# Will this change to a Trainium2 kernel pass its check?

The kernel runs 3 model parts in a row (dcn, ernie, nllbd) on the 8 cores of one Trainium2 chip. It is written with Tile and Bass and kept as a source tree under src/, which a build step joins into one file. The check builds it, runs it in the instruction-level simulator with the race detector on, and compares the outputs with a reference. The source before the change passes.

## The change

~~~diff
--- a/src/common/exchange.py
+++ b/src/common/exchange.py
@@ -41,16 +41,8 @@
         self._full(plan, len(distances) * each, [landing], late)
     def gather_half(self, *pieces, late=3000):
         each = self._each(4 * len(pieces))
-        slots = [self.free.pop(0) for p in range(4)]
-        for arm in self.tc.SwitchCoreId(POOL, n=NODE):
-            rank = arm.logical % 8
-            moves = [(2 * p + rank % 2, dst(rank // 2), src, each) for p in range(4) for dst, src in pieces]
-            routes = [Route(arm, to) for to, *_ in moves]
-            engines = share([r.mask & self.engines for r in routes], [m[3] for m in moves])
-            self.c.remote_dma_fused([r.transfer(m[1], m[2], e, slots[rank // 2]) for r, m, e in zip(routes, moves, engines)], local_sem=self.sent)
-        for p in range(4):
-            self.c.wait_inc(slots[p], len(pieces) * each, acquire=[dst(p) for dst, _ in pieces], expected_ns=late)
-        self.reads += 4 * len(pieces) * each
+        plan = lambda rank: [(2 * p + rank % 2, dst(rank // 2), src, each) for p in range(4) for dst, src in pieces]
+        self._full(plan, 4 * len(pieces) * each, [dst(p) for p in range(4) for dst, _ in pieces], late)
     def finish(self):
         self.c.wait_inc(self.sent, self.reads, block_collective=True)
     def scatter(self, plan, count, landing, late=3500):
--- a/src/common/stream.py
+++ b/src/common/stream.py
@@ -2,7 +2,7 @@
 from concourse import mybir
 from src.common.spmd import span
 SLOT = 4 * 1024
-PIECE, FAST, CALM, SLOW, SEMS = 2048, 12, 5, 3, 17
+PIECE, FAST, CALM, SLOW, SEMS = 2048, 9, 5, 3, 13
 def pieces(dst, src):
     rows, width = dst.shape[1], 2 * math.prod(dst.shape[2:])
     n = max(1, PIECE // width)
--- a/src/dcn/cross.py
+++ b/src/dcn/cross.py
@@ -12,13 +12,14 @@
         x = k[f"dcn.x{i}{'op'[peer]}"]
         project(k, self.acc, range(c.KT), [(w, 0, x, c.KT)], first=not peer, last=bool(peer))
         k.stream.release(f"dcn.c{i}.{peer}")
-    def finish(self):
+    def finish(self, seen=lambda *_: None):
         k, i, acc, nc = self.k, self.i, self.acc, self.k.nc
         first, xo = k["dcn.x0o"], k[f"dcn.x{i}o"]
         out, tmp = k.new(f"dcn.x{i + 1}o"), k.new("dcn.tmp")
         for m in range(c.KT):
             bias = k.dcn_vec.col(f"c{i}", m)
             nc.vector.scalar_tensor_tensor(tmp[:, m, :], acc(m), bias, first[:, m, :], op0=ALU.add, op1=ALU.mult)
+            seen(xo[:, m, :], tmp[:, m, :])
         nc.vector.tensor_tensor(out[:], tmp[:], xo[:], op=ALU.add)
         if i < 2:
             k.exchange.swap([(k[f"dcn.x{i + 1}p"][:], out[:])])
--- a/src/dcn/load.py
+++ b/src/dcn/load.py
@@ -14,11 +14,14 @@
     v = {n: k.ins[f"dcn_b_{n}"] for n in ("c0", "c1", "c2", "d2", "d3", "n")}
     v |= {"g": k.ins["dcn_g_n"], "d1": k.ins["dcn_b_d1"]}
     k.dcn_vec = Vectors(k, "dcn.vec", [(n, [a], a.shape[0] // 128) for n, a in v.items()], engine)
-def turn(k, h):
+def turn(k, h, banks):
     tiles, out = [k[f"dcn.n{i}"] for i in range(3)], k.new(("dcn.x0o", "dcn.x0p")[h])
-    pt = k.arena.bank(4 + h, (128, c.KT, c.ROWS), BF16, name="turn")
-    for kt in range(c.KT):
-        for t, (n, at, *_) in zip(tiles, c.row_tiles(0)):
-            k.nc.tensor.transpose(pt[:, kt, at : at + n], t[:, h, kt :: c.KT], k.ident[:n, :n])
-    (k.nc.scalar.copy if h else k.nc.vector.tensor_copy)(out[:], pt[:])
+    n = c.KT // 2
+    pts = [k.arena.bank(b, (128, n, c.ROWS), BF16, name="turn") for b in banks]
+    for t, (rows, at, *_) in zip(tiles, c.row_tiles(0)):
+        for kt in range(c.KT):
+            to = pts[kt // n][:, kt % n, at : at + rows]
+            k.nc.tensor.transpose(to, t[:, h, kt :: c.KT], k.ident[:rows, :rows])
+    for i, copy in enumerate((k.nc.vector.tensor_copy, k.nc.scalar.copy)):
+        copy(out[:, n * i : n * (i + 1)], pts[i][:])
 
--- a/src/dcn/norm.py
+++ b/src/dcn/norm.py
@@ -4,15 +4,21 @@
 ALU = mybir.AluOpType
 ACT = mybir.ActivationFunctionType
 HALVES = (slice(0, c.KT // 2), slice(c.KT // 2, c.KT))
-def center(k, bank):
-    nc, x = k.nc, k["dcn.x3o"]
-    own, send, cen, sq = (k.new("dcn." + n) for n in ("stat.o", "stat.s", "cen", "sq"))
-    ps = norms.column_sums(k, bank, [x[:]], c.ROWS)
-    nc.scalar.activation(own[:, 0, :], ps[:], ACT.Identity, scale=-1.0 / c.HALF)
-    for blocks in HALVES:
-        nc.vector.tensor_tensor(cen[:, blocks], x[:, blocks], norms.over(own[:, 0, :], c.KT // 2), op=ALU.add)
-        nc.scalar.activation(sq[:, blocks], cen[:, blocks], ACT.Square)
-    nc.scalar.activation(send[:, 0, :], ps[:], ACT.Identity, scale=1.0 / c.HALF)
+class Mean:
+    def __init__(self, k, bank):
+        self.k, self.n, self.sum = k, 0, k.arena.bank(bank, (128, c.ROWS), name="stat")
+    def add(self, *terms):
+        for x in terms:
+            self.n += 1
+            self.k.nc.tensor.matmul(self.sum[:], lhsT=self.k.ones[:], rhs=x, start=self.n == 1, stop=self.n == 2 * c.KT)
+    def center(self):
+        k, nc, x = self.k, self.k.nc, self.k["dcn.x3o"]
+        own, send, cen, sq = (k.new("dcn." + n) for n in ("stat.o", "stat.s", "cen", "sq"))
+        nc.scalar.activation(own[:, 0, :], self.sum[:], ACT.Identity, scale=-1.0 / c.HALF)
+        for blocks in HALVES:
+            nc.vector.tensor_tensor(cen[:, blocks], x[:, blocks], norms.over(own[:, 0, :], c.KT // 2), op=ALU.add)
+            nc.scalar.activation(sq[:, blocks], cen[:, blocks], ACT.Square)
+        nc.scalar.activation(send[:, 0, :], self.sum[:], ACT.Identity, scale=1.0 / c.HALF)
 def variance(k, bank):
     ps = norms.column_sums(k, bank, [k["dcn.sq"][:]], c.ROWS)
     own, send = k["dcn.stat.o"], k["dcn.stat.s"]
@@ -22,9 +28,11 @@
 def finish(k):
     nc, cen = k.nc, k["dcn.cen"]
     both, r, t = k.new("dcn.small"), k.new("dcn.r"), k.new("dcn.t")
-    nc.vector.tensor_tensor(both[:, 0:2, :], k["dcn.stat.o"][:], k["dcn.stat.p"][:], op=ALU.add)
+    own, peer = k["dcn.stat.o"], k["dcn.stat.p"]
     d, var, sq = (both[:, i, :] for i in range(3))
-    nc.vector.scalar_tensor_tensor(sq, d, 0.5, d, op0=ALU.mult, op1=ALU.mult)
+    nc.vector.tensor_tensor(d, own[:, 0, :], peer[:, 0, :], op=ALU.add)
+    nc.scalar.activation(sq, d, ACT.Square, scale=0.5**0.5)
+    nc.vector.tensor_tensor(var, own[:, 1, :], peer[:, 1, :], op=ALU.add)
     nc.vector.tensor_tensor(var, var, sq, op=ALU.add)
     norms.rstd(k, sq, var, c.EPS, scale=0.5, out=r[:])
     nc.vector.scalar_tensor_tensor(t[:], norms.over(d, c.KT), -0.5, cen[:], op0=ALU.mult, op1=ALU.add)
--- a/src/ernie/qkv.py
+++ b/src/ernie/qkv.py
@@ -10,6 +10,12 @@
     _scaled(k, 0, k["dcn.yo"][:, :, 64:])
     k.kv_acc = Accumulators(k, [KV], c.TOK, 2)
     _kv(k, 0)
+    k.square_sum = k.arena.bank(STAT, (128, c.TOK), name="stat")
+    _add(k, 0)
+def _add(k, half):
+    for i in range(half * c.KT, (half + 1) * c.KT):
+        x = k["ernie.sq"][:, i, :]
+        k.nc.tensor.matmul(k.square_sum[:], lhsT=k.ones[:], rhs=x, start=i == 0, stop=i == 2 * c.KT - 1)
 def _scaled(k, half, x):
     gx, sq = (k[n][:, half * c.KT : (half + 1) * c.KT, :] for n in ("ernie.gx", "ernie.sq"))
     norms.gain_and_square(k, x, gx, sq, k.ernie_vec.gains("g_a", half * c.KT), busy=half == 1)
@@ -29,12 +35,12 @@
     own, copies, tmp = k.new("ernie.k"), k.new("ernie.qs"), k.new("ernie.rope")
     raw = k.kv_acc.tiles[0][:, 0:1, :]
     nc.scalar.copy(copies[:, 1, 0:1], raw)
-    ps = norms.column_sums(k, STAT, [k["ernie.sq"][:]], c.TOK)
+    _add(k, 1)
     rot = turned(k, copies[:, 1, 0:1], ROT[1])
-    norms.rstd(k, r[:], ps[:], c.EPS, scale=1.0 / (2 * c.HALF), more=[(rs[:], k.root[:])])
+    norms.rstd(k, r[:], k.square_sum[:], c.EPS, scale=1.0 / (2 * c.HALF), more=[(rs[:], k.root[:])])
     ahead = _query(k, 0)
+    nc.vector.tensor_tensor(tab[:], k["ernie.tab"][:], norms.over(rs[:], 2), op=ALU.mult)
     v = values(k, r)
-    nc.vector.tensor_tensor(tab[:], k["ernie.tab"][:], norms.over(rs[:], 2), op=ALU.mult)
     rope(k, own[:], raw, rot, tmp[:, 1, :, 0:1])
     k.stream.release("ernie.kv")
     keys, all_v = k["ernie.keys"], k["ernie.v"]
--- a/src/schedule.py
+++ b/src/schedule.py
@@ -49,17 +49,17 @@
         for name in landing:
             k.new(name)
         shared = [k[n][:] for n in landing] + [k.y0[:, :], k.y1[:, :]]
+        load.vectors(k, nc.scalar)
         me, other = Core(nc.sync), Core(nc.scalar)
         x = load.tiles(k)
         load.fetch(k, x, 0, me, nc.sync)
         load.fetch(k, x, 1, other, nc.scalar)
-        load.vectors(k, nc.scalar)
         k.pipes = Pipes(tc)
         k.stream = Stream(tc, k.arena.sbuf_pool, k.arena.where["ring"], RING, nc.sync)
         dcn = dcn_plan.loads(ins, me)
         k.stream.follow(dcn)
         consts.build(k)
-        k.exchange = stack.enter_context(Exchange(tc, sems=29, shared=shared))
+        k.exchange = stack.enter_context(Exchange(tc, sems=26, shared=shared))
         norms.load_tables(k)
         stages(k, me, other)
 def stages(k, me, other):
@@ -67,6 +67,8 @@
         first_layer(k, me, other)
         early, late = ernie_config.EARLY, ernie_config.LATE
         qkv.own(k)
+        ernie_tables.build(k, 6)
+        warm.spin(k, 7, 20)
         qkv.peer(k)
         dcn_out.send(k, [4, 6, 7])
         k.nllbd_vec.cast(5)
@@ -99,10 +101,10 @@
             next(work, None)
 def first_layer(k, me, other):
     nc = k.nc
-    warm.spin(k, 7, 24)
-    load.turn(k, 0)
-    load.turn(k, 1)
-    both(cross.Layer(k, 0, [0, 1]), lambda: k.dcn_vec.cast(6))
+    warm.spin(k, 7, 28)
+    k.dcn_vec.cast(6)
+    load.turn(k, 0, [2, 3])
+    both(cross.Layer(k, 0, [0, 1]), lambda: load.turn(k, 1, [4, 5]))
     d1 = deep.First(k, [2, 3, 4, 5])
     d1.part(0)
     d1.part(1)
@@ -119,12 +121,12 @@
     k.stream.follow(ernie[3:] + nllbd[2:])
     c2 = cross.Layer(k, 2, [0, 1])
     c2.part(0)
-    ernie_tables.build(k, 6)
     c2.part(1)
-    c2.finish()
+    mean = norm.Mean(k, 2)
+    c2.finish(mean.add)
     second, h2 = deep.Own(k, "d2", k["dcn.h1o"], [4, 5], 2), k.new("dcn.h2o")
     second.product(0)
-    norm.center(k, 2)
+    mean.center()
     second.product(1)
     for bank in range(2):
         second.close(bank)
~~~

## Review

The change merges gather_half into _full, lowers the stream semaphores from 17 to 13 and Exchange sems from 29 to 26, and moves PSUM sums and transposes. Question: how do _full and the old gather_half in src/common/exchange.py pick semaphores, count increments and wait?

~~~text
$ cat -n src/common/exchange.py | sed -n '1,80p'
1	from concourse import mybir
2	from src.common.routes import ENGINES, NODE, Route, engines_in, share
3	CHIP = [list(range(8))]
4	POOL = [mybir.EngineType.Pool]
5	WIDE = 0xFFFF
6	class Exchange:
7	    def __init__(self, tc, sems, shared):
8	        self.tc, self.engines = tc, WIDE
9	        self.guard = tc.collective(replica_groups=CHIP, sems=sems, shared_outs=shared)
10	    def __enter__(self):
11	        self.c = self.guard.__enter__()
12	        self.sent, *self.free = self.c.sems
13	        self.reads = 0
14	        return self
15	    def __exit__(self, *args):
16	        return self.guard.__exit__(*args)
17	    def _send(self, slot, plan, done=None):
18	        for arm in self.tc.SwitchCoreId(POOL, n=NODE):
19	            moves = plan(arm.logical % 8)
20	            if not moves:
21	                continue
22	            routes = [Route(arm, to) for to, *_ in moves]
23	            scale = 2 if any(len(engines_in(r.mask)) < ENGINES for r in routes) and len({m[0] for m in moves}) == 1 else 1
24	            engines = share([r.mask & self.engines for r in routes], [m[3] // scale for m in moves])
25	            transfers = [r.transfer(m[1], m[2], e, slot) for r, m, e in zip(routes, moves, engines)]
26	            self.c.remote_dma_fused(transfers, local_sem=done)
27	    def _full(self, plan, used, landing, late):
28	        slot = self.free.pop(0)
29	        self._send(slot, plan, self.sent)
30	        self.c.wait_inc(slot, used, acquire=landing, expected_ns=late)
31	        self.reads += used
32	    def _each(self, n):
33	        return len(engines_in(self.engines)) // n
34	    def swap(self, pairs, late=3000):
35	        each = self._each(len(pairs))
36	        plan = lambda rank: [(rank ^ 1, dst, src, each) for dst, src in pairs]
37	        self._full(plan, each * len(pairs), [d for d, _ in pairs], late)
38	    def die(self, landing, source, distances, late=3000):
39	        each, first = self._each(len(distances)), distances[0]
40	        plan = lambda rank: [(rank ^ q, landing[:, q - first], source(rank, q), each) for q in distances]
41	        self._full(plan, len(distances) * each, [landing], late)
42	    def gather_half(self, *pieces, late=3000):
43	        each = self._each(4 * len(pieces))
44	        slots = [self.free.pop(0) for p in range(4)]
45	        for arm in self.tc.SwitchCoreId(POOL, n=NODE):
46	            rank = arm.logical % 8
47	            moves = [(2 * p + rank % 2, dst(rank // 2), src, each) for p in range(4) for dst, src in pieces]
48	            routes = [Route(arm, to) for to, *_ in moves]
49	            engines = share([r.mask & self.engines for r in routes], [m[3] for m in moves])
50	            self.c.remote_dma_fused([r.transfer(m[1], m[2], e, slots[rank // 2]) for r, m, e in zip(routes, moves, engines)], local_sem=self.sent)
51	        for p in range(4):
52	            self.c.wait_inc(slots[p], len(pieces) * each, acquire=[dst(p) for dst, _ in pieces], expected_ns=late)
53	        self.reads += 4 * len(pieces) * each
54	    def finish(self):
55	        self.c.wait_inc(self.sent, self.reads, block_collective=True)
56	    def scatter(self, plan, count, landing, late=3500):
57	        slot = self.free.pop(0)
58	        self._send(slot, plan)
59	        self.c.wait_inc(slot, count, acquire=landing, expected_ns=late)
60	    def to_rank0(self, pieces):
61	        slot, total = self.free.pop(0), 0
62	        for rank in range(8):
63	            total += sum(s for *_, s in pieces(rank)) // (1 if rank < 4 else 2)
64	        self._send(slot, lambda rank: [(0, dst, src, s) for dst, src, s in pieces(rank)])
65	        return slot, total
66	    def on_rank0(self, waits, engine_types, body):
67	        for arm in self.tc.SwitchCoreId(POOL + engine_types, n=NODE):
68	            if arm.logical % 8 == 0:
69	                for slot, total, buf in waits:
70	                    self.c.wait_inc(slot, total, acquire=[buf])
71	                body()
72	    def gather_all(self, dst, src, late=3500):
73	        self._broadcast(dst, src, late, repeat="R p f -> S p R f")
74	    def turn_all(self, dst, src, late=3500):
75	        self._broadcast(dst, src, late, rearrange="R p S f -> S p R f")
76	    def _broadcast(self, dst, src, late, **pattern):
77	        slot = self.free.pop(0)
78	        inc = self.c.remote_dma_broadcast_einops(dst, src, remote_sem=slot, local_sem=self.sent, **pattern)
79	        self.c.wait_inc(slot, inc, acquire=[dst], expected_ns=late)
80	        self.reads += self.tc.nc.gpsimd.remote_dma_broadcast_local_sem_inc
~~~

Exchange lines 27-31 and 42-53 show each _full takes one slot from free and counts all its increments there; gather_half took four slots and now takes one. The scale of line 23 stays 1 for four differing targets. The same lines leave the stage order open. Question: in which order does src/schedule.py place loads and stages before the change?

~~~text
$ cat -n src/schedule.py | sed -n '1,80p'
1	from contextlib import ExitStack
2	from concourse import mybir
3	from src.common import consts, norms, warm
4	from src.common.arena import Arena
5	from src.common.exchange import Exchange
6	from src.common.kernel import Kernel
7	from src.common.pipeline import Pipes
8	from src.common.spmd import Core
9	from src.common.stream import CALM, SLOT, SLOW, Stream
10	from src.dcn import config as dcn_config
11	from src.dcn import cross, deep, load, norm
12	from src.dcn import out as dcn_out
13	from src.dcn import plan as dcn_plan
14	from src.ernie import attention, mlp, oproj, qkv
15	from src.ernie import config as ernie_config
16	from src.ernie import out as ernie_out
17	from src.ernie import plan as ernie_plan
18	from src.ernie import tables as ernie_tables
19	from src.nllbd import config as nllbd_config
20	from src.nllbd import inputs, layer, memory
21	from src.nllbd import plan as nllbd_plan
22	from src.nllbd import tables as nllbd_tables
23	BF16 = mybir.dt.bfloat16
24	ET = mybir.EngineType
25	STAGES = [
26	    *("dcn.load", "dcn.c0", "dcn.d1", "dcn.c1", "dcn.d2", "dcn.d3", "ernie.qkv"),
27	    *("early.attn", "early.mlp", "nllbd.mem", "nllbd.run", "late.attn", "late.mlp"),
28	]
29	BESIDE = {
30	    "late.attn": {"early.attn", "early.mlp", "nllbd.mem", "nllbd.run"},
31	    "late.mlp": {"early.mlp", "nllbd.mem", "nllbd.run"},
32	}
33	RING = 27
34	def buffers():
35	    ring = [("ring", (128, RING * SLOT // 2), BF16, STAGES[0], STAGES[-1])]
36	    fixed = [(n, s, d, STAGES[0], STAGES[-1]) for n, s, d in consts.BUFFERS]
37	    return ring + fixed + dcn_plan.BUFFERS + ernie_plan.BUFFERS + nllbd_plan.BUFFERS
38	def shards():
39	    return dcn_config.shards() | ernie_config.shards() | nllbd_config.shards()
40	def run(tc, ins, outs):
41	    nc = tc.nc
42	    k = Kernel(tc, ins, outs)
43	    with ExitStack() as stack:
44	        k.arena = Arena(tc, STAGES, buffers(), BESIDE)
45	        k.arena.open(stack)
46	        k.y0 = nc.dram_tensor("y0_rank0", [1024, 1024], BF16)
47	        k.y1 = nc.dram_tensor("y1_rank0", [768, 1024], BF16)
48	        landing = dcn_plan.SHARED + ernie_plan.SHARED + nllbd_plan.SHARED
49	        for name in landing:
50	            k.new(name)
51	        shared = [k[n][:] for n in landing] + [k.y0[:, :], k.y1[:, :]]
52	        me, other = Core(nc.sync), Core(nc.scalar)
53	        x = load.tiles(k)
54	        load.fetch(k, x, 0, me, nc.sync)
55	        load.fetch(k, x, 1, other, nc.scalar)
56	        load.vectors(k, nc.scalar)
57	        k.pipes = Pipes(tc)
58	        k.stream = Stream(tc, k.arena.sbuf_pool, k.arena.where["ring"], RING, nc.sync)
59	        dcn = dcn_plan.loads(ins, me)
60	        k.stream.follow(dcn)
61	        consts.build(k)
62	        k.exchange = stack.enter_context(Exchange(tc, sems=29, shared=shared))
63	        norms.load_tables(k)
64	        stages(k, me, other)
65	def stages(k, me, other):
66	    with k.tc.manual_schedule(engines={ET.PE, ET.Activation, ET.DVE, ET.Pool, ET.SP}):
67	        first_layer(k, me, other)
68	        early, late = ernie_config.EARLY, ernie_config.LATE
69	        qkv.own(k)
70	        qkv.peer(k)
71	        dcn_out.send(k, [4, 6, 7])
72	        k.nllbd_vec.cast(5)
73	        nllbd_tables.mask(k)
74	        steps(k.memory, 1)
75	        work = other_work(k, late)
76	        fill = lambda gap: [work[step]() for step in FILL.get(gap, ())]
77	        front(k, early, fill)
78	        layer.run(k, [4, 5, 6, 7], fill, lambda: stored_early(k), lambda: stored_late(k, fill))
79	        k.exchange.finish()
80	FILL = {
~~~

The same lines leave the first layer open. Question: what order of bank use does first_layer in src/schedule.py have around the moved transposes and the Mean accumulation?

~~~text
$ cat -n src/schedule.py | sed -n '81,160p'
81	    "mo": ["attend"] * 2,
82	    "x1": ["attend"] * 2,
83	    "up": ["attend"],
84	    "pp": ["attend"] * 2,
85	    "over": ["attend"] * 2 + ["own"],
86	    "softmax 0": ["peer"],
87	    "m0": ["send x1"],
88	    "y0": ["norm"],
89	    "norm c": ["up 0", "up 1"],
90	    "m1": ["join 0 1", "up 2", "up 3"],
91	    "y1": ["join 2 3", "up 4"],
92	    "norm m": ["up 5"],
93	    "hid": ["join 4 5", "down 0", "down 1"],
94	    "end": ["send pp", "add"],
95	}
96	def steps(work, n=None):
97	    for _ in work if n is None else range(n):
98	        if n is not None:
99	            next(work, None)
100	def first_layer(k, me, other):
101	    nc = k.nc
102	    warm.spin(k, 7, 24)
103	    load.turn(k, 0)
104	    load.turn(k, 1)
105	    both(cross.Layer(k, 0, [0, 1]), lambda: k.dcn_vec.cast(6))
106	    d1 = deep.First(k, [2, 3, 4, 5])
107	    d1.part(0)
108	    d1.part(1)
109	    d1.finish()
110	    ernie_tables.fetch(k, other, nc.scalar)
111	    both(cross.Layer(k, 1, [0, 1]))
112	    deep.share(k, "d2", k["dcn.h1o"], [6, 7])
113	    nllbd_tables.vectors(k, nc.scalar)
114	    nllbd_tables.fetch(k, nc.scalar)
115	    ernie, nllbd = ernie_plan.loads(k.ins, me), nllbd_plan.loads(k.ins, me)
116	    k.stream.depth = CALM
117	    k.stream.follow(nllbd[:2] + ernie[:3])
118	    k.stream.depth = SLOW
119	    k.stream.follow(ernie[3:] + nllbd[2:])
120	    c2 = cross.Layer(k, 2, [0, 1])
121	    c2.part(0)
122	    ernie_tables.build(k, 6)
123	    c2.part(1)
124	    c2.finish()
125	    second, h2 = deep.Own(k, "d2", k["dcn.h1o"], [4, 5], 2), k.new("dcn.h2o")
126	    second.product(0)
127	    norm.center(k, 2)
128	    second.product(1)
129	    for bank in range(2):
130	        second.close(bank)
131	        second.relu(bank, h2, "d2")
132	    norm.variance(k, 3)
133	    deep.share(k, "d3", h2, [6, 7])
134	    norm.finish(k)
135	    third = deep.Own(k, "d3", h2, [0, 1, 2, 3], 1, "d3", "n")
136	    for m in range(dcn_config.KT):
137	        third.product(m)
138	    for m in range(dcn_config.KT):
139	        third.close(m)
140	    norm.output(k, third.acc)
141	    k.memory = memory.run(k, [6, 7], [2, 3])
142	    steps(k.memory, 4)
143	def both(layer, between=lambda: None):
144	    layer.part(0)
145	    between()
146	    layer.part(1)
147	    layer.finish()
148	def other_work(k, part):
149	    out = oproj.Output(k, part, [0, 1])
150	    up, down = mlp.Up(k, part, [(2, 3), (0, 1)]), mlp.Down(k, part, [[0, 1, 2, 3]] * 2)
151	    def norm():
152	        norms.load_tables(k)
153	        oproj.peer(k, part, 2)
154	    def half(i):
155	        down.product(i)
156	        down.keep(i)
157	    def send():
158	        down.exchange()
159	        k.stream.release(*("ernie." + n for n in ("o", "gate", "up", "down")))
160	    def add():
~~~

Open hazards: shared banks, the moved mean. New hazard: build moves behind qkv.own. Question: which tiles does build read?

~~~text
$ cat -n src/ernie/tables.py | sed -n '1,80p'
1	import numpy as np
2	from concourse import mybir
3	from src.common.spmd import span
4	from src.common.stream import fetch as fetch_group
5	from src.common.vectors import Vectors
6	from src.ernie import config as c
7	BF16 = mybir.dt.bfloat16
8	ALU = mybir.AluOpType
9	def fetch(k, core, engine):
10	    n, tq = k.new("ernie.tab.n"), k.new("ernie.tq")
11	    moves = [
12	        (n[:, 2 * i + t, :], c.rows_of(k.ins[name], t * c.TILE, c.TILE, span(core.pair, 1)))
13	        for i, name in enumerate(("ernie_cos", "ernie_sin"))
14	        for t in range(2)
15	    ]
16	    rows = np.arange(c.HEADS * c.ROWS) % c.ROWS * c.STRIDE
17	    places = rows[None, :, None] + c.ROWS * c.STRIDE * np.arange(2) + np.arange(4)[:, None, None]
18	    table = k.nc.inline_tensor(places.astype(np.float32))
19	    moves.append((tq[:], table[span(core.pair, 1)].rearrange("o n e -> (o n) e")))
20	    fetch_group(k.tc, engine, k.tc.alloc_semaphore("ernie_tables"), moves, [n, tq])
21	    own, other = core.halves(c.HALF)
22	    items = [(n, [k.ins["ernie_" + n][span(at, c.HALF)] for at in (own, other)], c.KT) for n in ("g_a", "g_m")]
23	    k.ernie_vec = Vectors(k, "ernie.vec", items, engine)
24	def build(k, bank):
25	    nc = k.nc
26	    k.ernie_vec.cast(bank)
27	    dup, n, tab = k.new("ernie.tab.d"), k["ernie.tab.n"], k.new("ernie.tab")
28	    pairs = n[:].rearrange("p a (f o) -> p (a f) o", o=1).broadcast_to([c.TILE, 4 * c.DIM // 2, 2])
29	    nc.vector.tensor_copy(dup[:].rearrange("p a (f o) -> p (a f) o", o=2), pairs)
30	    pt = k.arena.bank(bank, (128, 4, c.TILE), BF16, name="turn")
31	    for i in range(4):
32	        nc.tensor.transpose(pt[:, i, :], dup[:, i, :], k.ident[: c.TILE, : c.TILE])
33	    nc.scalar.copy(tab[:].rearrange("p a (t n) -> p (a t) n", t=2), pt[:])
34	    rotation(k)
35	    tk, mask, tq = k.new("ernie.tk"), k.new("ernie.mask"), k["ernie.tq"]
36	    nc.gpsimd.iota(tk[:], pattern=[[1, 4], [c.STRIDE, c.KEYS]], base=0, channel_multiplier=0, allow_small_or_imprecise_dtypes=True)
37	    for e in range(2):
38	        nc.vector.tensor_scalar(mask[:, e], tk[:], tq[:, e : e + 1], c.NEG, op0=ALU.is_gt, op1=ALU.mult)
39	def rotation(k):
40	    nc, r = k.nc, k.new("ernie.turn")
41	    view = r[:].rearrange("p (f o) -> p f o", o=2)
42	    nc.gpsimd.memset(r[:], 0.0)
43	    for at, fill, base in ((0, -1.0, -1), (1, 1.0, 0)):
44	        nc.gpsimd.affine_select(
45	            out=view[:, :, at], in_=view[:, :, at], pattern=[[-2, 64]], compare_op=ALU.not_equal, fill=fill, base=base, channel_multiplier=1
46	        )
~~~

The same results leave the reader side of the qkv stage open. Question: which tiles does src/ernie/qkv.py create, and which banks does it use in own and peer?

~~~text
$ cat -n src/ernie/qkv.py | sed -n '1,80p'
1	from concourse import mybir
2	from src.common import norms
3	from src.common.matmul import Accumulators, blocked, project
4	from src.ernie import config as c
5	F32, BF16 = mybir.dt.float32, mybir.dt.bfloat16
6	ALU = mybir.AluOpType
7	KV, STAT, Q, ROT = 4, 5, (6, 7, 0, 1), (2, 3)
8	def own(k):
9	    k.new("ernie.gx"), k.new("ernie.sq")
10	    _scaled(k, 0, k["dcn.yo"][:, :, 64:])
11	    k.kv_acc = Accumulators(k, [KV], c.TOK, 2)
12	    _kv(k, 0)
13	def _scaled(k, half, x):
14	    gx, sq = (k[n][:, half * c.KT : (half + 1) * c.KT, :] for n in ("ernie.gx", "ernie.sq"))
15	    norms.gain_and_square(k, x, gx, sq, k.ernie_vec.gains("g_a", half * c.KT), busy=half == 1)
16	def _kv(k, half):
17	    w = k.stream.get("ernie.kv")[:, half].rearrange("p m k c -> p k m c")
18	    project(k, k.kv_acc, range(2), [(w, 0, k["ernie.gx"][:, half * c.KT :], c.KT)], first=half == 0, last=half == 1)
19	def _query(k, g):
20	    acc = Accumulators(k, [Q[g]], c.TOK, 2)
21	    w = [blocked(t[:]) for t in k.stream.both("ernie.q")]
22	    project(k, acc, range(2), [(w[h], 0, k["ernie.gx"][:, h * c.KT :], c.KT) for h in range(2)], column=2 * g)
23	    return acc.tiles[0][:]
24	def peer(k):
25	    nc = k.nc
26	    _scaled(k, 1, k["dcn.yp"][:])
27	    _kv(k, 1)
28	    r, rs, tab = k.new("ernie.r"), k.new("ernie.rs"), k.new("ernie.tabr")
29	    own, copies, tmp = k.new("ernie.k"), k.new("ernie.qs"), k.new("ernie.rope")
30	    raw = k.kv_acc.tiles[0][:, 0:1, :]
31	    nc.scalar.copy(copies[:, 1, 0:1], raw)
32	    ps = norms.column_sums(k, STAT, [k["ernie.sq"][:]], c.TOK)
33	    rot = turned(k, copies[:, 1, 0:1], ROT[1])
34	    norms.rstd(k, r[:], ps[:], c.EPS, scale=1.0 / (2 * c.HALF), more=[(rs[:], k.root[:])])
35	    ahead = _query(k, 0)
36	    v = values(k, r)
37	    nc.vector.tensor_tensor(tab[:], k["ernie.tab"][:], norms.over(rs[:], 2), op=ALU.mult)
38	    rope(k, own[:], raw, rot, tmp[:, 1, :, 0:1])
39	    k.stream.release("ernie.kv")
40	    keys, all_v = k["ernie.keys"], k["ernie.v"]
41	    k.exchange.gather_half(
42	        (lambda pair: keys[:, pair], own[:, 0]), (lambda pair: all_v[pair * c.KEYS : (pair + 1) * c.KEYS], v[:])
43	    )
44	    q = k.new("ernie.q")
45	    for g in range(4):
46	        raw, copy = ahead, copies[:, g % 2]
47	        nc.scalar.copy(copy, raw)
48	        ahead = _query(k, g + 1) if g < 3 else None
49	        rot = turned(k, copy, ROT[g % 2])
50	        out = q[:, :, 2 * g : 2 * g + 2, :].rearrange("p s h n -> p h s n")
51	        rope(k, out, raw, rot, tmp[:, g % 2])
52	    k.stream.release("ernie.q.0", "ernie.q.1")
53	def values(k, r):
54	    raw, v = k.new("ernie.vr"), k.new("ernie.vo")
55	    k.nc.vector.tensor_tensor(raw[:], k.kv_acc(1), r[:], op=ALU.mult)
56	    pt = k.arena.bank(STAT, (c.KEYS, c.KEY_TILES, c.DIM), BF16, name="turn")
57	    for t in range(c.KEY_TILES):
58	        k.nc.tensor.transpose(pt[:, t, :], raw[:, t * c.KEYS : (t + 1) * c.KEYS], k.ident[:])
59	    k.nc.scalar.copy(v[:], pt[:])
60	    return v
61	def turned(k, copy, bank):
62	    n = copy.shape[1]
63	    rot = k.arena.bank(bank, (128, n, c.TOK), F32, name="rot")
64	    for i in range(n):
65	        k.nc.tensor.matmul(rot[:, i, :], lhsT=k["ernie.turn"][:], rhs=copy[:, i, :], start=i == 0, stop=i == n - 1)
66	    return rot[:]
67	def rope(k, out, raw, rot, tmp):
68	    nc, tab, n = k.nc, k["ernie.tabr"], raw.shape[1]
69	    cos, sin = (norms.over(tab[:, i, :], n) for i in range(2))
70	    a, b = tmp[:, 0], tmp[:, 1]
71	    nc.vector.tensor_tensor(a, raw, cos, op=ALU.mult)
72	    nc.vector.tensor_tensor(b, rot, sin, op=ALU.mult)
73	    if len(out.shape) == 4:
74	        a, b = (x.rearrange("p h (s n) -> p h s n", n=c.ROWS) for x in (a, b))
75	    nc.vector.tensor_tensor(out, a, b, op=ALU.add)
~~~

build reads tab.n and tq and calls ernie_vec.cast, while qkv.own reads ernie_vec.gains (line 15, through _scaled at line 10), which now comes before the cast. Hazards: unwritten gains, banks 2 to 6. Question: when does src/common/vectors.py write what gains returns?

~~~text
$ cat -n src/common/vectors.py | sed -n '1,60p'
1	from concourse import mybir
2	from src.common.stream import fetch
3	class Vectors:
4	    def __init__(self, k, name, items, engine):
5	        self.k, self.at, self.groups, moves = k, {}, [], []
6	        self.raw, self.tile = k.new(name + ".raw"), k.new(name + ".cols")
7	        self.short = k.new(name + ".short") if name + ".short" in k.arena.specs else None
8	        for key, views, m in items:
9	            if not self.groups or self.groups[-1][0] != m:
10	                self.groups.append([m, 0])
11	            g = len(self.groups) - 1
12	            self.at[key] = g, self.groups[g][1]
13	            for v in views:
14	                row = self.groups[g][1]
15	                moves.append((self.rows(g)[row : row + 1], v.rearrange("(o n) -> o n", o=1)))
16	                self.groups[g][1] += 1
17	        self.first = [0]
18	        for m, rows in self.groups:
19	            self.first.append(self.first[-1] + m * even(rows))
20	        fetch(k.tc, engine, k.tc.alloc_semaphore(name.replace(".", "_")), moves, [self.raw])
21	    def rows(self, g):
22	        at = 128 * sum(m for m, _ in self.groups[:g])
23	        return self.raw[:, at : at + 128 * self.groups[g][0]]
24	    def cast(self, bank):
25	        nc, n = self.k.nc, self.first[-1]
26	        pt = self.k.arena.bank(bank, (128, n), mybir.dt.bfloat16, name="turn")
27	        for g, (m, rows) in enumerate(self.groups):
28	            for b in range(m):
29	                at = self.first[g] + b * even(rows)
30	                nc.tensor.transpose(pt[:, at : at + rows], self.rows(g)[:rows, b::m], self.k.ident[:rows, :rows])
31	        for g, (m, rows) in enumerate(self.groups):
32	            blocks = slice(self.first[g], self.first[g + 1])
33	            tiles = [t[:, blocks].rearrange("p (m r) -> p m r", m=m)[:, :, :rows] for t in (pt, self.tile, self.short) if t]
34	            for out in tiles[1:]:
35	                nc.vector.tensor_copy(out, tiles[0])
36	    def place(self, key, index):
37	        g, row = self.at[key]
38	        view, b = divmod(index, self.groups[g][0])
39	        return self.first[g] + b * even(self.groups[g][1]) + row + view
40	    def col(self, key, index=0):
41	        i = self.place(key, index)
42	        return self.tile[:, i : i + 1]
43	    def gains(self, key, first):
44	        at, step = self.place(key, first), even(self.groups[self.at[key][0]][1])
45	        tile = lambda n: self.tile if n == 1 else self.short
46	        return lambda i, n: tile(n)[:, at + step * i : at + step * (i + n - 1) + 1 : step]
47	    def seed(self, accs, *keys):
48	        nc, ident = self.k.nc, self.k.ident
49	        for m in range(accs.blocks):
50	            for i, key in enumerate(keys):
51	                g, row = self.at[key]
52	                step, n = self.groups[g]
53	                pick = ident[:n, row : row + 1].broadcast_to([n, accs.used])
54	                start = i == 0 and accs.opens_bank(m)
55	                nc.tensor.matmul(accs(m), lhsT=self.rows(g)[:n, m::step], rhs=pick, start=start, stop=False)
56	def even(n):
57	    return n + n % 2
~~~

cast at lines 31-35 is what writes cols and short. Question: where are ernie_vec, its cast and its gains used over the whole of src?

~~~text
$ grep -rnE 'ernie_vec|\.cast\(|def gains|def cast|\.gains\(' src
src/ernie/tables.py:23:    k.ernie_vec = Vectors(k, "ernie.vec", items, engine)
src/ernie/tables.py:26:    k.ernie_vec.cast(bank)
src/ernie/qkv.py:15:    norms.gain_and_square(k, x, gx, sq, k.ernie_vec.gains("g_a", half * c.KT), busy=half == 1)
src/ernie/oproj.py:29:    norms.gain_and_square(k, x, gx, sq, k.ernie_vec.gains("g_m", half * c.KT))
src/schedule.py:72:        k.nllbd_vec.cast(5)
src/schedule.py:105:    both(cross.Layer(k, 0, [0, 1]), lambda: k.dcn_vec.cast(6))
src/common/vectors.py:24:    def cast(self, bank):
src/common/vectors.py:43:    def gains(self, key, first):
~~~

The grep shows tables.py line 26 as the only cast of ernie_vec, now after qkv.own. Question: how does gain_and_square read the gains, and on which engines?

~~~text
$ cat -n src/common/norms.py | sed -n '1,80p'
1	from concourse import mybir
2	ALU = mybir.AluOpType
3	ACT = mybir.ActivationFunctionType
4	TABLES = "natural_log_exp_and_others"
5	def load_tables(k):
6	    k.nc.scalar.preload_act_table_set(TABLES)
7	def rstd(k, work, var, eps, scale=1.0, out=None, more=()):
8	    k.nc.scalar.activation(work, var, ACT.Ln, bias=k.eps[eps][: work.shape[0], :], scale=scale)
9	    for view, factor in more:
10	        k.nc.scalar.activation(view, work, ACT.Exp, bias=factor, scale=-0.5)
11	    k.nc.scalar.activation(work if out is None else out, work, ACT.Exp, scale=-0.5)
12	def column_sums(k, bank, parts, width):
13	    ps = k.arena.bank(bank, (128, width), name="stat")
14	    blocks = [p[:, i, :] for p in parts for i in range(p.shape[1])]
15	    for i, x in enumerate(blocks):
16	        k.nc.tensor.matmul(ps[:], lhsT=k.ones[:], rhs=x, start=i == 0, stop=i == len(blocks) - 1)
17	    return ps
18	def gain_and_square(k, x, gx, sq, gain, busy=False):
19	    n, blocks, width = x.shape
20	    if width > 64:
21	        for i in range(blocks):
22	            k.nc.vector.tensor_scalar(gx[:, i, :], x[:, i, :], gain(i, 1), None, op0=ALU.mult)
23	    else:
24	        wide = gain(0, blocks).rearrange("p (b o) -> p b o", o=1).broadcast_to([n, blocks, width])
25	        k.nc.vector.tensor_tensor(gx, x, wide, op=ALU.mult)
26	    if busy:
27	        k.nc.vector.tensor_tensor(sq, x, x, op=ALU.mult)
28	    else:
29	        k.nc.scalar.activation(sq, x, ACT.Square)
30	def over(ap, n):
31	    return ap.rearrange("p (o w) -> p o w", o=1).broadcast_to([ap.shape[0], n, ap.shape[1]])
~~~

norms.py line 22 and line 24-25 read the gains on the vector engine. The vectors lines leave open the library side. Question: which library lines speak of reads of uninitialised tiles or tiles whose slot was released?

~~~text
$ grep -rnE '[Uu]ninit|unwritten|never written|released tile|stale tile|read before write|ReadBefore' lib/concourse
(library or docs, not printed)
~~~

bass_interp_rust.pyi 453-465 describe a check of unwritten bytes on by default. Question: what exactly does that check raise on?

~~~text
$ cat -n lib/concourse/bass_interp_rust.pyi | sed -n '445,475p'
(library or docs, not printed)
~~~

The stub says that, with the check left on as by default, a read raises if it finds unwritten bytes or bytes of another tensor. The order of deep and memory banks remains. Question: which banks does src/nllbd/memory.py hold across the steps around the moved build on bank 6?

~~~text
$ cat -n src/nllbd/memory.py | sed -n '1,60p'
1	from concourse import mybir
2	from src.nllbd import config as c
3	from src.nllbd import proj
4	BF16 = mybir.dt.bfloat16
5	def run(k, turned, banks):
6	    nc, n, t = k.nc, k.stream.get("nllbd.mem"), k.new("nllbd.mem.t")
7	    for i in range(0, c.KT, 2):
8	        pt = k.arena.bank(turned[i // 2 % 2], (128, 2, c.MEM_TILES, 128), BF16, name="turn")
9	        for b in range(2):
10	            for j in range(c.MEM_TILES):
11	                nc.tensor.transpose(pt[:, b, j, :], n[:, j, i + b :: c.KT], k.ident[:])
12	        nc.scalar.copy(t[:, i : i + 2, :], pt[:].rearrange("p b t n -> p b (t n)"))
13	        if i == c.KT - 2:
14	            k.stream.release("nllbd.mem")
15	        yield
16	    proj.heads(k, proj.small(k, "ck"), t, "b_ck", k.new("nllbd.ck")[:], banks[0])
17	    yield
18	    yield from proj.row_tiles(k, proj.small(k, "cv"), t, c.MEM_TILES, "b_cv", k.new("nllbd.cv")[:], banks[1])
~~~

memory.py lines 7-15 end the transposes on banks 6 and 7 within the four steps of schedule.py line 142, so bank 6 is free for build. Question: does the check stop at the gains read before their cast?

## Verdict

1. The change moves ernie_tables.build from c2, before qkv.own, to after it. A grep over src shows tables.py line 26, inside build, as the only cast of ernie_vec; vectors.py lines 31-35 there write cols and short.
2. qkv.own reaches _scaled (line 10), which passes gains("g_a"). norms.py line 22 reads them on the vector engine. The manual order puts this read before the copy in cast. Before the change cast came first; now nothing has written cols or short. The simulator stub, lines 461-463, says such a read raises while check_uninitialized_reads is on, its default. This weighs most and likely fires.
3. Bank 6: memory.py lines 7-15 finish within schedule.py line 142. Mean on bank 2 takes 2 * KT terms, stop at 2 * KT; d2 is on 4 and 5.
4. Exchange: four slots become one (lines 28-30, 44), 29 less 3 is 26; the sum of one slot is awaited in full.

Forecast: bad read.

## The check

~~~text
tile_stack_dcn_ernie_nllbd.py: 39 modules, 1662 lines
E   concourse.bass_interp.WorkerFailure: Worker process crashed during simulation: 1 (exit code 1), 2 (exit code 1)
E   Worker 1 raised RuntimeError: Attempt to read data for sbuf tensor ernie_vec_cols_624 (id: 57) accessed memory that's uninitialized [len(self.mem_ids) = 168]
E   caused by RuntimeError: in instruction I-1808: OpDebugInfo(OpDebugInfoData { op_name: None, tensorizer_id: None, filename: Some("tile_stack_dcn_ernie_nllbd.py"), lineno: Some(409), bass_funcname: Some("common_norms__gain_and_square"), kernel_name: Some("test_tile_stack_dcn_ernie_nllbd:timed_kernel"), 
E   (The other workers' errors are in this exception's `raised`, and on stderr.)
1 failed
~~~

## Finding the cause

The run stopped at a read of ernie_vec_cols in gain_and_square as uninitialized. The build order in the changed tree needs exact lines. Question: where do the changed src files now call ernie_tables.build, the two c2 parts and the ernie_vec cast?

~~~text
$ grep -rnE 'ernie_tables\.|c2\.part|ernie_vec|qkv\.|warm\.spin' src
src/ernie/tables.py:23:    k.ernie_vec = Vectors(k, "ernie.vec", items, engine)
src/ernie/tables.py:26:    k.ernie_vec.cast(bank)
src/ernie/qkv.py:21:    norms.gain_and_square(k, x, gx, sq, k.ernie_vec.gains("g_a", half * c.KT), busy=half == 1)
src/ernie/oproj.py:29:    norms.gain_and_square(k, x, gx, sq, k.ernie_vec.gains("g_m", half * c.KT))
src/nllbd/layer.py:23:    warm.spin(k, banks[2], 30)
src/schedule.py:69:        qkv.own(k)
src/schedule.py:70:        ernie_tables.build(k, 6)
src/schedule.py:71:        warm.spin(k, 7, 20)
src/schedule.py:72:        qkv.peer(k)
src/schedule.py:104:    warm.spin(k, 7, 28)
src/schedule.py:112:    ernie_tables.fetch(k, other, nc.scalar)
src/schedule.py:123:    c2.part(0)
src/schedule.py:124:    c2.part(1)
~~~

The same output leaves open whether other cores raised on another tensor. Question: which errors does check.log list for each worker?

~~~text
$ grep -rnE 'RuntimeError: (Attempt|Race|Sem|dead)|Worker [0-9]+ raised|SemaphoreRace|RaceCondition' check.log
33:RuntimeError: Attempt to read data for sbuf tensor ernie_vec_cols_624 (id: 57) accessed memory that's uninitialized [len(self.mem_ids) = 168]
51:RuntimeError: Attempt to read data for sbuf tensor ernie_vec_cols_624 (id: 57) accessed memory that's uninitialized [len(self.mem_ids) = 168]
66:E   Worker 1 raised RuntimeError: Attempt to read data for sbuf tensor ernie_vec_cols_624 (id: 57) accessed memory that's uninitialized [len(self.mem_ids) = 168]
~~~

Both crashed workers name ernie_vec_cols, and the changed src calls build at schedule.py line 70, after qkv.own at line 69. The patch takes the cast out of build and puts it between the two c2 parts. Question: does the check pass with the cast back in its old place?

The message names a read of ernie_vec_cols in gain_and_square as uninitialized. The tile ernie.vec.cols is made in Vectors.__init__, and vectors.py lines 31-35 fill it in cast; the one cast of ernie_vec is tables.py line 26, inside build. The change moved ernie_tables.build from between the two parts of c2 to schedule.py line 70, one line after qkv.own at line 69. qkv.own calls gain_and_square with gains("g_a"), so norms.py line 22 reads the columns on the vector engine, ahead of the copies that cast puts on the same engine in the manual order. The rest of build, the tables, turn matrix and mask, has its readers in qkv.peer or later as far as read, so it can stay behind qkv.own.

~~~diff
--- a/src/ernie/tables.py
+++ b/src/ernie/tables.py
@@ -23,7 +23,6 @@
     k.ernie_vec = Vectors(k, "ernie.vec", items, engine)
 def build(k, bank):
     nc = k.nc
-    k.ernie_vec.cast(bank)
     dup, n, tab = k.new("ernie.tab.d"), k["ernie.tab.n"], k.new("ernie.tab")
     pairs = n[:].rearrange("p a (f o) -> p (a f) o", o=1).broadcast_to([c.TILE, 4 * c.DIM // 2, 2])
     nc.vector.tensor_copy(dup[:].rearrange("p a (f o) -> p (a f) o", o=2), pairs)
--- a/src/schedule.py
+++ b/src/schedule.py
@@ -121,6 +121,7 @@
     k.stream.follow(ernie[3:] + nllbd[2:])
     c2 = cross.Layer(k, 2, [0, 1])
     c2.part(0)
+    k.ernie_vec.cast(6)
     c2.part(1)
     mean = norm.Mean(k, 2)
     c2.finish(mean.add)
~~~

The check likely passes: the gains are written during c2, before qkv.own reads them, and the rest of build stays after qkv.own. The risk left open is the reuse of stream semaphores when the depth falls from 9 to 5 over 13 semaphores.

~~~text
tile_stack_dcn_ernie_nllbd.py: 39 modules, 1662 lines
Relative error of output 0 in the simulator: 4.449e-03
Relative error of output 1 in the simulator: 5.387e-03
Relative error of output 2 in the simulator: 6.326e-03
1 passed
~~~

The fix was run again with one part left out at a time (lines of the changed kernel):
- src/ernie/tables.py:26: not needed, the check passes without it.
- src/schedule.py:124: needed, the last part left.

What is left of the fix, which passes:

~~~diff
--- a/src/schedule.py
+++ b/src/schedule.py
@@ -121,6 +121,7 @@
     k.stream.follow(ernie[3:] + nllbd[2:])
     c2 = cross.Layer(k, 2, [0, 1])
     c2.part(0)
+    k.ernie_vec.cast(6)
     c2.part(1)
     mean = norm.Mean(k, 2)
     c2.finish(mean.add)
~~~

## Why

The change moved ernie_tables.build in src/schedule.py from between the two parts of c2 to the line after qkv.own. Inside build, src/ernie/tables.py line 26 held the only cast of ernie_vec, and that cast fills the tile ernie.vec.cols. qkv.own passes gains("g_a") to gain_and_square, where src/common/norms.py line 22 reads that tile on the vector engine, so the read came first in the written order. The run stopped in gain_and_square with ernie_vec_cols reported as uninitialized. With k.ernie_vec.cast(6) added between the c2 parts and nothing else in the changed tree altered, the check passed, even with the cast in build left in place; that isolates the missing early cast. In these runs, the kernel failed when its only cast of ernie_vec was written after qkv.own, and passed when a cast was written before it.

Read before the verdict: src/common/exchange.py:1-80, src/schedule.py:1-80, src/schedule.py:81-160, src/ernie/tables.py:1-80, src/ernie/qkv.py:1-80, src/common/vectors.py:1-60, src/common/norms.py:1-80, lib/concourse/bass_interp_rust.pyi:445-475, src/nllbd/memory.py:1-60.
